# Will this change to a Trainium2 kernel pass its check?

The kernel runs 3 model parts in a row (bertb, ebf, cerebras) on the 8 cores of one Trainium2 chip. It is written with Tile and Bass and kept as a source tree under src/, which a build step joins into one file. The check builds it, runs it in the instruction-level simulator with the race detector on, and compares the outputs with a reference. The source before the change passes.

## The change

~~~diff
--- a/src/cerebras/attend.py
+++ b/src/cerebras/attend.py
@@ -33,6 +33,7 @@
         accumulate(nc, k.arena.bank(u, 128, 128), [(values(i), t["prob2T"][:, u, i, :]) for i in range(2)]).then_inc(s.pe, 1)
         nc.vector.wait_ge(s.pe, n.pe + 7 + u)
         nc.vector.tensor_copy(t["mix_own"][:, 128 * u : 128 * u + 128], k.arena.bank(u, 128, 128)).then_inc(s.dve, 1)
+    exchange.granted(k, "cer_free")
     for part, sem, dve in ((slice(0, 256), "mix2a", 11), (slice(256, 384), "mix2b", 12)):
         nc.gpsimd.wait_ge(s.dve, n.dve + dve)
         exchange.gather(k, t["mix_all"][:, :, part], t["mix_own"][:, part], sem, "R p f -> S p R f")
--- a/src/common/exchange.py
+++ b/src/common/exchange.py
@@ -5,6 +5,12 @@
     k.nc.gpsimd.remote_dma_broadcast_einops(out, in_, remote_sem=k.s.rx[sem], local_sem=k.s.tx, rearrange=pattern)
 def gather(k, out, in_, sem, pattern, **sizes):
     k.nc.gpsimd.remote_dma_broadcast_einops(out, in_, remote_sem=k.s.rx[sem], local_sem=k.s.tx, repeat=pattern, sizes=sizes or None)
+def grant(k, sem, pe=0, dve=0):
+    k.nc.gpsimd.wait_ge(k.s.pe, pe)
+    k.nc.gpsimd.wait_ge(k.s.dve, dve)
+    k.nc.gpsimd.remote_sem_update_broadcast(remote_sem=k.s.rx[sem], local_sem=k.s.granted)
+def granted(k, sem):
+    k.nc.gpsimd.wait_ge(k.s.rx[sem], ARRIVED)
 def arms(k):
     for arm in k.nc.gpsimd.switch_core_id(n=128):
         rank = arm.logical % N_CORE
@@ -25,6 +31,7 @@
     for arm in k.nc.gpsimd.switch_core_id(n=128):
         k.nc.gpsimd.wait_ge(k.s.sent, engines(arm.logical % N_CORE) * sends)
     k.nc.gpsimd.wait_ge(k.s.tx, ARRIVED * broadcasts)
+    k.nc.gpsimd.wait_ge(k.s.granted, ARRIVED * 3)
 def engines(rank):
     return 16 if rank < 4 else 8
 
--- a/src/common/sems.py
+++ b/src/common/sems.py
@@ -11,9 +11,10 @@
     rx: dict
     tx: object
     sent: object
+    granted: object
     done: object
 ATT = ("sc", "mx", "nm", "rw", "rc", "st", "ex", "av", "mv")
-RX = ("mix0a", "mix0b", "key0", "key1", "val0", "val1", "hand", "seg2", "mix2a", "mix2b", "row2a", "row2b", "sum2a", "sum2b", "out0", "out1", "out2a", "out2b")
+RX = ("mix0a", "mix0b", "key0", "key1", "val0", "val1", "hand", "seg2", "mix2a", "mix2b", "row2a", "row2b", "sum2a", "sum2b", "out0", "out1", "out2a", "out2b", "kv_free", "hand_free", "cer_free")
 FIRST = ("pid", "wk", "wq", "wv", "x0", "x1", "x2", "x3", "x4", "vec", "row", "rows0", "xpad", "own", "bcast", "bcast0", "pbpad", "row1", "row2", "vec2", "xs2", "ebf_bias0", "ebf_bias1")
 def alloc(tc):
     new = tc.alloc_semaphore
@@ -28,6 +29,7 @@
         rx={k: new(f"rx_{k}") for k in RX},
         tx=new("tx"),
         sent=new("sent"),
+        granted=new("granted"),
         done=new("done"),
     )
 
--- a/src/ebf/hand.py
+++ b/src/ebf/hand.py
@@ -22,6 +22,7 @@
     op.then_inc(s.pe, 1)
     nc.vector.wait_ge(s.pe, n.pe + 1)
     nc.vector.tensor_copy(t["hand_own"][:].rearrange("p c q -> p (c q)"), k.arena.bank16(0, 128, 6 * m)).then_inc(s.dve, 1)
+    exchange.granted(k, "hand_free")
     nc.gpsimd.wait_ge(s.dve, n.dve + 1)
     to, mine = t["hand_all"][:].rearrange("p r c q -> p r (c q)"), t["hand_own"][:].rearrange("p c q -> p (c q)")
     exchange.gather(k, to, mine, "hand", "R p f -> S p R f")
--- a/src/ebf/project.py
+++ b/src/ebf/project.py
@@ -44,6 +44,7 @@
 def send(k, n):
     nc, s, t = k.nc, k.s, k.t
     nc.gpsimd.wait_ge(s.tx, 32)
+    exchange.granted(k, "kv_free")
     for i in range(2):
         nc.gpsimd.wait_ge(s.dve, n.dve - 3 + i)
         nc.gpsimd.wait_ge(s.act, n.act - 3 + 2 * i)
--- a/src/schedule.py
+++ b/src/schedule.py
@@ -38,7 +38,7 @@
             n = bertb(k, pid)
             n = ebf(k, n, pid)
             cerebras(k, n, pid)
-        store(tc, outs, dram, t)
+        store(tc, outs, dram, t, pid)
 def first_loads(k):
     consts.load_id(k.nc, k.s, k.t)
     load.first_sync(k)
@@ -68,6 +68,7 @@
     ffn.residual(k)
     n = vec.transpose(nc, s, n, k.arena, t["vec_rows"], t["ident"], t["vec"], 4)
     n = ffn.project(k, n, padded)
+    exchange.grant(k, "kv_free", pe=n.pe)
     stream.load(nc, s, [u for u in k.u.values() if 0 < u.after <= ebf_plan.PE_ATTEND])
     n = norms.norm_a(k, n)
     n = taps.gate(k, n)
@@ -85,6 +86,7 @@
     n = taps.prob_rows(k, n)
     n = norms.norm_m0(k, n, bertb_plan.PE_END)
     output.send(k, n)
+    exchange.grant(k, "hand_free", dve=n.dve)
     n = gate.up(k, n)
     n = ebf_project.queries(k, n)
     queries = n
@@ -112,6 +114,7 @@
     n = fold.values(k, n, 1)
     n = hand.send(k, n, normed)
     n = fold.weights(k, n, "v", ebf_plan.PE_HAND + 1)
+    exchange.grant(k, "cer_free", dve=n.dve)
     ebf_output.send(k, n)
     exchange.collect(k, "out0", output.SENDS)
     return n
@@ -128,12 +131,11 @@
     for i in range(2):
         n = cer_mlp.total(k, n, i)
         cer_output.send(k, n, i)
-    for i in range(2):
         exchange.collect(k, "out2" + "ab"[i], 1)
     exchange.leave(k, 14, output.SENDS + ebf_output.SENDS + 2)
-def store(tc, outs, dram, t):
+def store(tc, outs, dram, t, pid):
     nc = tc.nc
-    with tc.If(nc.partition_id() == 0):
+    with tc.If(pid == 0):
         for i in range(2):
             nc.sync.dma_start(out=outs[i][:, :], in_=dram[f"y{i}"][:, :])
         for i in range(2):
~~~

## Review

The diff adds three grant semaphores (kv_free, hand_free, cer_free), a granted count of ARRIVED * 3, moves the out2 collects into the send loop, and passes pid to store. What order do the calls in src/schedule.py give in bertb, where the diff puts the kv_free grant?

~~~text
$ cat -n src/schedule.py | sed -n '1,80p'
1	from contextlib import ExitStack
2	from src.bertb import attend, ffn, load, norms, output, project
3	from src.bertb import plan as bertb_plan
4	from src.cerebras import attend as cer_attend
5	from src.cerebras import fold
6	from src.cerebras import load as cer_load
7	from src.cerebras import mlp as cer_mlp
8	from src.cerebras import out as cer_out
9	from src.cerebras import output as cer_output
10	from src.cerebras import plan as cer_plan
11	from src.cerebras import project as cer_project
12	from src.common import arena as A
13	from src.common import consts, exchange, sems, stream, vec
14	from src.common.kernel import Kernel
15	from src.common.types import BF16, Counts
16	from src.ebf import attend as ebf_attend
17	from src.ebf import gate, hand, merge, mlp, norm_in, taps
18	from src.ebf import load as ebf_load
19	from src.ebf import output as ebf_output
20	from src.ebf import plan as ebf_plan
21	from src.ebf import project as ebf_project
22	def run(tc, ins, outs):
23	    nc = tc.nc
24	    with ExitStack() as stack:
25	        arena = A.Arena(nc, stack)
26	        t = consts.tensors(arena) | bertb_plan.tensors(arena) | ebf_plan.tensors(arena) | cer_plan.tensors(arena)
27	        shapes = {"y0": [1280, 768], "y1": [768, 768], "y1_all": [256, 768], "xpad": [264, 768], "pbpad": [12, ebf_plan.PB]}
28	        dram = {name: nc.dram_tensor(f"{name}_rows", shape, BF16) for name, shape in shapes.items()}
29	        k = Kernel(nc, sems.alloc(tc), t, {}, arena, ins, dram)
30	        done = {(k.s.done, 1): [dram["y0"][:]], (k.s.done, 2): [dram["y1"][:]], (k.s.done, 3): [t["y2_all0"][:]]}
31	        rest = done[k.s.done, 4] = [x[:] for name, x in t.items() if name != "y2_all0"] + [arena.psum[:]]
32	        rest += [dram[x][:] for x in ("y1_all", "xpad", "pbpad")]
33	        with tc.tile_critical(name="stack", done=done):
34	            first_loads(k)
35	            pid = nc.sync.partition_id()
36	            k.u.update(stream.place(arena, bertb_plan.units(ins) + ebf_plan.units(ins, dram["pbpad"], pid) + cer_plan.units(ins, pid)))
37	            rest += [u.tensor[:] for u in k.u.values()]
38	            n = bertb(k, pid)
39	            n = ebf(k, n, pid)
40	            cerebras(k, n, pid)
41	        store(tc, outs, dram, t)
42	def first_loads(k):
43	    consts.load_id(k.nc, k.s, k.t)
44	    load.first_sync(k)
45	    load.first_act(k)
46	def bertb(k, pid):
47	    nc, s, t = k.nc, k.s, k.t
48	    n = consts.emit(nc, s, Counts(), t)
49	    load.first_pool(k)
50	    early = [u for u in k.u.values() if not u.after]
51	    stream.load(nc, s, early[:6])
52	    load.rows_sync(k)
53	    load.own_sync(k, pid)
54	    stream.load(nc, s, early[6:])
55	    vec.load(nc, s, k.ins, t["vec_rows"])
56	    cer_load.columns(k, pid)
57	    ebf_load.position_bias(k)
58	    n = project.frames(k, n)
59	    n = project.emit(k, n)
60	    n = ffn.pads(k, n)
61	    n = attend.emit(k, n)
62	    n = attend.send_segs(k, n)
63	    n = attend.send_rest(k, n)
64	    padded = n.pool
65	    n = ffn.zero_rows(k, n)
66	    load.late_sync(k)
67	    ebf_load.rows(k, n.pool)
68	    ffn.residual(k)
69	    n = vec.transpose(nc, s, n, k.arena, t["vec_rows"], t["ident"], t["vec"], 4)
70	    n = ffn.project(k, n, padded)
71	    stream.load(nc, s, [u for u in k.u.values() if 0 < u.after <= ebf_plan.PE_ATTEND])
72	    n = norms.norm_a(k, n)
73	    n = taps.gate(k, n)
74	    n = taps.merge(k, n)
75	    before_up = n
76	    ffn.up(k, n)
77	    n = ffn.down(k, before_up)
78	    n = norms.norm_m1(k, n, bertb_plan.PE_DOWN + 1)
79	    return taps.select(k, n)
80	def ebf(k, n, pid):
~~~

Lines 46 to 79 give the bertb order, and the diff puts the kv_free grant between ffn.project and the stream.load of line 71. The gated sends and collects lie after line 80. In which order do queries, the ebf sends, the grants and the cerebras steps follow?

~~~text
$ cat -n src/schedule.py | sed -n '80,145p'
80	def ebf(k, n, pid):
81	    n = norm_in.emit(k, n)
82	    n = ebf_project.keys(k, n)
83	    n = ebf_project.values(k, n)
84	    ebf_project.send(k, n)
85	    n = taps.prob_rows(k, n)
86	    n = norms.norm_m0(k, n, bertb_plan.PE_END)
87	    output.send(k, n)
88	    n = gate.up(k, n)
89	    n = ebf_project.queries(k, n)
90	    queries = n
91	    n = gate.scale(k, n)
92	    ebf_attend.begin(k, queries._replace(pe=n.pe))
93	    n = gate.gains(k, n)
94	    n = taps.late_pads(k, n)
95	    n = ebf_attend.emit(k, n)
96	    n = cer_load.zero(k, n)
97	    cer_load.rows(k, n, pid)
98	    stream.load(k.nc, k.s, [u for u in k.u.values() if u.after > ebf_plan.PE_ATTEND])
99	    n = merge.project(k, n)
100	    n = merge.emit(k, n)
101	    n = fold.bias_column(k, n)
102	    n = mlp.norm_m(k, n)
103	    normed = n.dve
104	    n = fold.keys_queries(k, n, 3)
105	    n = mlp.turn(k, n, normed)
106	    before_up = n
107	    mlp.up(k, n, n.dve)
108	    n = fold.weights(k, n, "kq", ebf_plan.PE_NORM_M + 1)
109	    n = mlp.down(k, before_up._replace(dve=n.dve))
110	    n = hand.norm_rows(k, n)
111	    normed = n.dve
112	    n = fold.values(k, n, 1)
113	    n = hand.send(k, n, normed)
114	    n = fold.weights(k, n, "v", ebf_plan.PE_HAND + 1)
115	    ebf_output.send(k, n)
116	    exchange.collect(k, "out0", output.SENDS)
117	    return n
118	def cerebras(k, n, pid):
119	    n = cer_load.masks(k, n)
120	    cer_load.residual(k, pid)
121	    n = cer_project.emit(k, n)
122	    n = cer_attend.emit(k, n)
123	    n = cer_out.emit(k, n)
124	    n = cer_mlp.norm_m(k, n)
125	    exchange.collect(k, "out1", ebf_output.SENDS)
126	    n = cer_mlp.up(k, n)
127	    n = cer_mlp.down(k, n)
128	    for i in range(2):
129	        n = cer_mlp.total(k, n, i)
130	        cer_output.send(k, n, i)
131	    for i in range(2):
132	        exchange.collect(k, "out2" + "ab"[i], 1)
133	    exchange.leave(k, 14, output.SENDS + ebf_output.SENDS + 2)
134	def store(tc, outs, dram, t):
135	    nc = tc.nc
136	    with tc.If(nc.partition_id() == 0):
137	        for i in range(2):
138	            nc.sync.dma_start(out=outs[i][:, :], in_=dram[f"y{i}"][:, :])
139	        for i in range(2):
140	            nc.sync.dma_start(out=outs[2][128 * i : 128 * i + 128, :], in_=t[f"y2_all{i}"][:])
~~~

The earlier lines left open how the exchange counts work. What are ARRIVED, arms, collect and leave in src/common/exchange.py, and which engine waits in each?

~~~text
$ cat -n src/common/exchange.py | sed -n '1,60p'
1	from concourse import replica_groups as groups
2	N_CORE = 8
3	ARRIVED = 16
4	def scatter(k, out, in_, sem, pattern):
5	    k.nc.gpsimd.remote_dma_broadcast_einops(out, in_, remote_sem=k.s.rx[sem], local_sem=k.s.tx, rearrange=pattern)
6	def gather(k, out, in_, sem, pattern, **sizes):
7	    k.nc.gpsimd.remote_dma_broadcast_einops(out, in_, remote_sem=k.s.rx[sem], local_sem=k.s.tx, repeat=pattern, sizes=sizes or None)
8	def arms(k):
9	    for arm in k.nc.gpsimd.switch_core_id(n=128):
10	        rank = arm.logical % N_CORE
11	        phys = groups.logical_to_physical_core_id(arm.logical - rank)
12	        to = type(arm.pa).from_phys(phys)
13	        mask = groups.get_dma_mask_from_physical(arm.pa.phys, phys)
14	        def send(out, in_, sem):
15	            k.nc.gpsimd.remote_dma(
16	                out_ap=out, in_ap=in_, remote_sem=k.s.rx[sem], local_sem=k.s.sent, pid=to.pnc, routing_id=to.rid, dma_engine_mask=mask
17	            )
18	        yield rank, send
19	def collect(k, sem, count):
20	    for arm in k.nc.gpsimd.switch_core_id(n=128):
21	        if arm.logical % N_CORE == 0:
22	            k.nc.gpsimd.wait_ge(k.s.rx[sem], count * sum(engines(r) for r in range(N_CORE)))
23	    k.nc.gpsimd.nop().then_inc(k.s.done, 1)
24	def leave(k, broadcasts, sends):
25	    for arm in k.nc.gpsimd.switch_core_id(n=128):
26	        k.nc.gpsimd.wait_ge(k.s.sent, engines(arm.logical % N_CORE) * sends)
27	    k.nc.gpsimd.wait_ge(k.s.tx, ARRIVED * broadcasts)
28	def engines(rank):
29	    return 16 if rank < 4 else 8
~~~

collect waits on rank 0 for all senders and every core's Pool then adds one to done; leave waits on sent and tx. Those lines did not show the grant primitive's semantics. Where does lib/ define remote_sem_update_broadcast?

~~~text
$ grep -rnE 'remote_sem_update|remote_dma_broadcast' lib/concourse
(library or docs, not printed)
~~~

The condition pid == 0 uses a value read on nc.sync alone, schedule.py line 35. What do the library files say of engines that a register value, partition id or condition belongs to?

~~~text
$ grep -rnE 'partition_id\(|not (loaded|available|defined) on|ScalarValue.*engines|tc\.If\(' lib/concourse
(library or docs, not printed)
~~~

The increment of a broadcast update is not yet shown. Where in lib/concourse/kernels/custom_comms are the expected remote and local counts of broadcast updates written?

~~~text
$ grep -rnE 'remote_sem_inc|remote_dma_broadcast_local_sem_inc|sem_update_broadcast|hostgen.*(queue|ring|order)' lib/concourse/kernels/custom_comms/integration.py
(library or docs, not printed)
~~~

Schedule line 70 places ffn.project before the kv_free grant on Pool and line 71 places stream.load after it. Which weights and Pool counts do the matmuls of src/bertb/ffn.py project wait for?

~~~text
$ cat -n src/bertb/ffn.py | sed -n '1,80p'
1	from src.bertb.config import LOC, WIDE
2	from src.bertb.plan import ATT, B_DOWN, B_O, PE_VEC
3	from src.common import stream
4	from src.common.mm import accumulate, pair
5	from src.common.types import ACT
6	from src.common.vec import column
7	COLS = (slice(0, 64), slice(64, WIDE))
8	ORDER = (1, 0)
9	def halves(k, i, bank):
10	    if i:
11	        return [pair(k.arena, bank, 128)[:, b] for b in range(2)]
12	    return [k.arena.bank(bank, 64, 384, row0=64 * b) for b in range(2)]
13	def pads(k, n):
14	    k.nc.gpsimd.wait_ge(k.s.pe, PE_VEC)
15	    for name in ("recv", "x1T", "hidT"):
16	        k.nc.gpsimd.memset(k.t[name][:, :, LOC:], 0.0).then_inc(k.s.pool, 1)
17	    return n._replace(pool=n.pool + 3)
18	def zero_rows(k, n):
19	    k.nc.gpsimd.memset(k.t["rows1"][:], 0.0).then_inc(k.s.pool, 1)
20	    return n._replace(pool=n.pool + 1)
21	def residual(k):
22	    nc, s, t = k.nc, k.s, k.t
23	    nc.tensor.wait_ge(s.first["own"], 64)
24	    nc.tensor.wait_ge(s.first["rows0"], 32)
25	    nc.tensor.wait_ge(s.att["mx"], ATT["mx"])
26	    for i in ORDER:
27	        rows, m = ((64, 64), (120, 128))[i]
28	        for b, ps in enumerate(halves(k, i, 2 * i)):
29	            part = slice(384 * b, 384 * b + 384)
30	            accumulate(nc, ps, [(t["ident"][0:rows, 0:m], t["own"][0:rows, i, part])], stop=False)
31	            accumulate(nc, ps, [(t["ones"][:, 0:m], t["rows0"][:, B_O + 384 * b : B_O + 384 * b + 384])], start=False, stop=False)
32	def project(k, n, pool):
33	    nc, s, t = k.nc, k.s, k.t
34	    wo = [k.u[f"bertb_wo{h}"] for h in range(2)]
35	    for w in wo:
36	        stream.arrived(nc.tensor, s, w)
37	    nc.tensor.wait_ge(s.pool, pool)
38	    for i in ORDER:
39	        nc.tensor.wait_ge(s.rx["mix0b" if i == 0 else "mix0a"], 16)
40	        for r in range(8):
41	            for b, ps in enumerate(halves(k, i, 2 * i)):
42	                w = wo[r % 2].tensor[:, r // 2, 384 * b : 384 * b + 384]
43	                op = accumulate(nc, ps, [(t["recv"][:, r, COLS[i]], w)], start=False, stop=r == 7)
44	        op.then_inc(s.pe, 1)
45	    return n._replace(pe=n.pe + 2)
46	def up(k, n):
47	    nc, s, t = k.nc, k.s, k.t
48	    nc.tensor.wait_ge(s.dve, n.dve)
49	    nc.tensor.wait_ge(s.act, n.act)
50	    for h in range(24):
51	        w = k.u[f"bertb_up{h // 6}"]
52	        if h % 6 == 0:
53	            stream.arrived(nc.tensor, s, w)
54	        ps, free = k.arena.bank(h % 4, 128, LOC), (s.act, n.act + h - 3) if h >= 4 else None
55	        weights = lambda c: w.tensor[:, c, 128 * (h % 6) : 128 * (h % 6) + 128]
56	        accumulate(nc, ps, [(weights(c), t["x1T"][:, c, 0:LOC]) for c in range(6)], after=free).then_inc(s.pe, 1)
57	        nc.scalar.wait_ge(s.pe, n.pe + h + 1)
58	        bias = t["vec"][:, column("bertb_b_up") + h : column("bertb_b_up") + h + 1]
59	        nc.scalar.activation(out=t["hidT"][:, h, 0:LOC], in_=ps, func=ACT.Gelu_apprx_tanh, bias=bias).then_inc(s.act, 1)
60	    return n._replace(pe=n.pe + 24, act=n.act + 24)
61	def down(k, n):
62	    nc, s, t = k.nc, k.s, k.t
63	    for i in ORDER:
64	        m = (64, 128)[i]
65	        for b, ps in enumerate(halves(k, i, 4 + 2 * i)):
66	            bias = t["rows0"][:, B_DOWN + 384 * b : B_DOWN + 384 * b + 384]
67	            accumulate(nc, ps, [(t["ones"][:, 0:m], bias)], stop=False)
68	            for c in range(3):
69	                accumulate(nc, ps[:, 128 * c : 128 * c + 128], [(t["x1T"][:, 3 * b + c, COLS[i]], t["ident"][:])], start=False, stop=False)
70	    for i in ORDER:
71	        for h in range(24):
72	            w = k.u[f"bertb_down{h // 6}"]
73	            if i == ORDER[0]:
74	                if h % 6 == 0:
75	                    stream.arrived(nc.tensor, s, w)
76	                nc.tensor.wait_ge(s.act, n.act + h + 1)
77	            for b, ps in enumerate(halves(k, i, 4 + 2 * i)):
78	                part = w.tensor[:, h % 6, 384 * b : 384 * b + 384]
79	                op = accumulate(nc, ps, [(t["hidT"][:, h, COLS[i]], part)], start=False, stop=h == 23)
80	            if h == 23 or (h % 6 == 5 and i == ORDER[1]):
~~~

Whether units loaded after the kv_free grant feed ffn.project is open. Which queue and which after count does src/common/stream.py use for each unit load?

~~~text
$ cat -n src/common/stream.py | sed -n '1,70p'
1	from typing import NamedTuple
2	from src.common.arena import BASE, N_SLOT, SLOT
3	from src.common.sems import N_LOAD
4	from src.common.types import BF16
5	class Unit(NamedTuple):
6	    name: str
7	    shape: list
8	    halves: list
9	    done: int
10	    third: tuple = ()
11	def by_chunks(source, k):
12	    rows = slice(None)
13	    return [((rows, slice(0, k)), source[:, 0:k]), ((rows, slice(k, None)), source[:, k:])]
14	class Placed(NamedTuple):
15	    name: str
16	    tensor: object
17	    number: int
18	    halves: list
19	    after: int
20	    third: tuple
21	def place(arena, units):
22	    out = {}
23	    for u, unit in enumerate(units):
24	        assert len(unit.halves) == 2, unit.name
25	        t = arena.place(unit.name, unit.shape, BF16, BASE + u % N_SLOT * SLOT)
26	        out[unit.name] = Placed(unit.name, t, u, unit.halves, units[u - N_SLOT].done if u >= N_SLOT else 0, unit.third)
27	    return out
28	def load(nc, s, units):
29	    for p in units:
30	        if p.after:
31	            nc.sync.wait_ge(s.pe, p.after)
32	        if p.number >= N_LOAD:
33	            nc.sync.wait_ge(s.load[p.number % N_LOAD], 32 * (p.number // N_LOAD))
34	        for index, source in p.halves:
35	            nc.sync.dma_start(out=p.tensor[index], in_=source).then_inc(s.load[p.number % N_LOAD], 16)
36	        if p.third:
37	            nc.sync.dma_start(out=p.tensor[p.third[0]], in_=p.third[1]).then_inc(s.first[p.name], 16)
38	def arrived(engine, s, p):
39	    engine.wait_ge(s.load[p.number % N_LOAD], 32 * (p.number // N_LOAD + 1))
40	    if p.third:
41	        engine.wait_ge(s.first[p.name], 16)
~~~

Loads run on nc.sync, stream.py lines 31 to 37. The moved collect makes rank 0 wait on Pool for out2a before the second half. Does total for i equal to 1 in src/cerebras/mlp.py put Pool work behind that wait which other cores need for out2a?

~~~text
$ cat -n src/cerebras/mlp.py | sed -n '44,105p'
44	        stream.arrived(nc.tensor, s, k.u[f"cerebras_up{b}"])
45	    for h in range(6):
46	        ps, free = k.arena.bank(1 + h % 4, 128, T), (s.act, n.act + h - 3) if h >= 4 else None
47	        w = lambda c: k.u[f"cerebras_up{c // 6}"].tensor[:, c % 6, 128 * h : 128 * h + 128]
48	        accumulate(nc, ps, [(w(c), t["h4T"][:, c, :]) for c in range(12)], after=free).then_inc(s.pe, 1)
49	        nc.scalar.wait_ge(s.pe, n.pe + h + 1)
50	        nc.scalar.activation(out=t["hid4T"][:, h, :], in_=ps, func=ACT.Gelu_apprx_tanh, bias=bias[h]).then_inc(s.act, 1)
51	    return n._replace(pe=n.pe + 6, act=n.act + 6)
52	def down(k, n):
53	    nc, s, t = k.nc, k.s, k.t
54	    nc.tensor.wait_ge(s.act, n.act)
55	    for b in range(2):
56	        stream.arrived(nc.tensor, s, k.u[f"cerebras_down{b}"])
57	    for i in range(2):
58	        hid = lambda h: t["hid4T"][:, h, 128 * i : 128 * i + 128]
59	        for j in range(4):
60	            w, ps = k.u[f"cerebras_down{j // 2}"].tensor, k.arena.bank(4 * i + j, 128, 384)
61	            accumulate(nc, ps, [(hid(h), w[:, h, 384 * (j % 2) : 384 * (j % 2) + 384]) for h in range(6)]).then_inc(s.pe, 1)
62	            dst = t["part"][:, i, 384 * j : 384 * j + 384]
63	            if j % 2:
64	                nc.scalar.wait_ge(s.pe, n.pe + 4 * i + j + 1)
65	                nc.scalar.copy(dst, ps).then_inc(s.act, 1)
66	            else:
67	                nc.vector.wait_ge(s.pe, n.pe + 4 * i + j + 1)
68	                nc.vector.tensor_copy(dst, ps).then_inc(s.dve, 1)
69	        nc.gpsimd.wait_ge(s.dve, n.dve + 2 * i + 2)
70	        nc.gpsimd.wait_ge(s.act, n.act + 2 * i + 2)
71	        exchange.scatter(k, t["sum_all"][:, :, i, :], t["part"][:, i, :], "sum2" + "ab"[i], "R p (S c) -> S p R c")
72	    return n._replace(pe=n.pe + 8, dve=n.dve + 4, act=n.act + 4)
73	def total(k, n, i):
74	    nc, s, t = k.nc, k.s, k.t
75	    ps = k.arena.bank(i, 128, COLS)
76	    nc.tensor.wait_ge(s.dve, n.dve)
77	    nc.tensor.wait_ge(s.act, n.act)
78	    bias = (t["ones"][:, 0:128], t["rows2"][:, B_DOWN : B_DOWN + COLS])
79	    accumulate(nc, ps, [(t["ident"][:], t["row_own"][:, i, 0:COLS]), bias], stop=False)
80	    warm(k, 2, (8, 4)[i])
81	    nc.tensor.wait_ge(s.rx["sum2" + "ab"[i]], 16)
82	    accumulate(nc, ps, [(t["ident"][:], t["sum_all"][:, r, i, :]) for r in range(8)], start=False).then_inc(s.pe, 1)
83	    nc.vector.wait_ge(s.pe, n.pe + 1)
84	    nc.vector.tensor_copy(t["y2"][0:64, i, :], ps[0:64]).then_inc(s.dve, 1)
85	    nc.scalar.wait_ge(s.pe, n.pe + 1)
86	    nc.scalar.copy(t["y2"][64:128, i, :], ps[64:128]).then_inc(s.act, 1)
87	    return n._replace(pe=n.pe + 1, dve=n.dve + 1, act=n.act + 1)
~~~

Both scatters of sum2 lie in down, mlp.py lines 69 to 71, before either total, and total names no Pool work, so the moved collect blocks no sum2 data. Which lines in src/ put work or waits on gpsimd?

~~~text
$ grep -rnE 'gpsimd|s\.pool|exchange\.(gather|scatter)' src
src/ebf/output.py:4:    k.nc.gpsimd.wait_ge(k.s.dve, n.dve)
src/ebf/output.py:5:    k.nc.gpsimd.wait_ge(k.s.act, n.act)
src/ebf/hand.py:7:    nc.gpsimd.wait_ge(s.tx, 96)
src/ebf/hand.py:8:    nc.gpsimd.wait_ge(s.dve, n.dve)
src/ebf/hand.py:9:    nc.gpsimd.wait_ge(s.act, n.act)
src/ebf/hand.py:10:    exchange.gather(k, k.dram["y1_all"][:, :], x, "seg2", "R p f -> S (R p) f")
src/ebf/hand.py:25:    nc.gpsimd.wait_ge(s.dve, n.dve + 1)
src/ebf/hand.py:27:    exchange.gather(k, to, mine, "hand", "R p f -> S p R f")
src/ebf/project.py:33:    nc.tensor.wait_ge(s.pool, n.pool)
src/ebf/project.py:46:    nc.gpsimd.wait_ge(s.tx, 32)
src/ebf/project.py:48:        nc.gpsimd.wait_ge(s.dve, n.dve - 3 + i)
src/ebf/project.py:49:        nc.gpsimd.wait_ge(s.act, n.act - 3 + 2 * i)
src/ebf/project.py:52:        exchange.gather(k, to, mine, f"key{i}", "R p f -> S p R f")
src/ebf/project.py:53:    nc.gpsimd.wait_ge(s.dve, n.dve)
src/ebf/project.py:54:    nc.gpsimd.wait_ge(s.act, n.act)
src/ebf/project.py:57:        exchange.gather(k, t["value_all"][:, :, part], t["value_own"][:, part], f"val{i}", "R (g i) f -> S (R i) g f", g=6)
src/ebf/merge.py:62:    nc.tensor.wait_ge(s.pool, n.pool)
src/ebf/gate.py:52:    nc.gpsimd.wait_ge(s.dve, n.dve + 4)
src/ebf/gate.py:53:    nc.gpsimd.tensor_tensor(t["var_g"][:, 1:2], t["var_g"][:, 0:1], t["par"][0:LOC, 4:5], ALU.pow).then_inc(s.pool, 1)
src/ebf/gate.py:54:    nc.vector.wait_ge(s.pool, n.pool + 1)
src/ebf/taps.py:5:    k.nc.gpsimd.wait_ge(k.s.dve, n.dve)
src/ebf/taps.py:6:    k.nc.gpsimd.wait_ge(k.s.pool, n.pool)
src/ebf/taps.py:8:    k.nc.gpsimd.tensor_scalar(b_q, b_q, 0.125, None, ALU.mult).then_inc(k.s.pool, 1)
src/ebf/taps.py:13:    k.nc.gpsimd.tensor_scalar(mid, mid, 1.0, None, ALU.add).then_inc(k.s.pool, 1)
src/ebf/taps.py:14:    k.nc.gpsimd.wait_ge(k.s.pool, n.pool + 1)
src/ebf/taps.py:18:    k.nc.gpsimd.memset(k.t["ones_f"][:], 1.0).then_inc(k.s.pool, 1)
src/ebf/taps.py:20:        k.nc.gpsimd.memset(k.t[name][..., first:], 0.0).then_inc(k.s.pool, 1)
src/ebf/taps.py:21:    k.nc.gpsimd.wait_ge(k.s.pool, n.pool + 4)
src/ebf/taps.py:22:    k.nc.gpsimd.tensor_copy(k.t["sel"][:, 0:OWN].rearrange("p (g q) -> p g q", g=3), own(k.t["ident"][0:LOC, 0:LOC])).then_inc(k.s.pool, 1)
src/ebf/taps.py:25:    k.nc.gpsimd.wait_ge(k.s.pool, n.pool)
src/ebf/taps.py:26:    k.nc.gpsimd.memset(k.t["prob"][96:128], 0.0).then_inc(k.s.pool, 1)
src/ebf/taps.py:27:    k.nc.gpsimd.wait_ge(k.s.pool, n.pool + 1)
src/ebf/taps.py:30:    k.nc.gpsimd.wait_ge(k.s.dve, n.dve)
src/ebf/taps.py:32:        k.nc.gpsimd.memset(k.t[name][:, :, OWN:], 0.0).then_inc(k.s.pool, 1)
src/ebf/taps.py:39:        k.nc.gpsimd.tensor_tensor(t[out][:, c], eye, tap.unsqueeze(2).broadcast_to(shape), ALU.mult).then_inc(k.s.pool, 1)
src/ebf/attend.py:70:    k.nc.scalar.wait_ge(k.s.pool, n.pool)
src/ebf/load.py:10:    nc.sync.wait_ge(s.pool, pool)
src/common/norm.py:15:    nc.gpsimd.wait_ge(s.dve, dve)
src/common/norm.py:16:    nc.gpsimd.tensor_scalar(col(VAR), col(VAR), eps, None, ALU.add).then_inc(s.pool, 1)
src/common/norm.py:17:    nc.gpsimd.wait_ge(s.pool, pool + 1)
(105 lines in all)
~~~

The grep pointed to lib/concourse/kernels/custom_comms/integration.py lines 415 to 427: what increments does a broadcast update make?

~~~text
$ cat -n lib/concourse/kernels/custom_comms/integration.py | sed -n '385,432p'
(library or docs, not printed)
~~~

Integration.py lines 415 to 427 show a signal that is asserted to be a broadcast trigger instruction, and a wait on its own local semaphore; they hold no gather. The engine question of pid is still open. An earlier grep pointed to lib/concourse/tile.py line 2711 for a Tile If on a register. Do those lines restrict such a register's engines?

~~~text
$ cat -n lib/concourse/tile.py | sed -n '2660,2730p'
(library or docs, not printed)
~~~

Tile.py lines 2705 to 2711 build an If from a slot index taken for an engine argument; they did not show the engine check of If, so pid stays open. Does the changed kernel pass?

## Verdict

1. The change adds three grant signals with Pool waits, moves each out2 collect directly behind its send, and branches the store on the pid read on nc.sync. No printed diff line removes a guarding wait.
2. Grant counts: integration.py lines 415 to 427 use the broadcast instruction and local increment for signals. Remote count 16 from eight cores is likely, not read; a smaller count would deadlock.
3. Grant order: each grant precedes its wait in Pool order (schedule.py lines 70/84, 87/113, 114/122). The kv_free grant waits for ffn.project, whose matmuls wait for loads on nc.sync (stream.py 31 to 37) and padded Pool work ahead of it. The cer_free grant waits for dve n.dve, as ebf/output.py line 4 does with the same n. For hand_free the DVE side of norm_m0 was not opened; a stall there is unlikely.
4. Separate granted and rx names keep tx at 14 broadcasts, so tx waits 32 and 96 keep their incrementers.
5. Collect: both sum2 scatters precede the totals (mlp.py 69 to 71), and total has no Pool work, so rank 0 blocks no data others need. done still reaches 3, then 4.
6. Heaviest open risk: If on a value of nc.sync alone. The store arm issues on nc.sync. The If is weighed as likely accepted.

Forecast: passes.

## The check

~~~text
tile_stack_bertb_ebf_cerebras.py: 43 modules, 2075 lines
Relative error of output 0 in the simulator: 3.541e-03
Relative error of output 1 in the simulator: 5.658e-03
Relative error of output 2 in the simulator: 6.468e-03
1 passed
~~~

## What the pass rests on

The check passed, so the If on pid and the signal counts held. In the changed src/cerebras/attend.py, where does the cer_free wait stand on Pool, and which Pool sends follow it in that function?

~~~text
$ cat -n src/cerebras/attend.py | sed -n '15,45p'
15	        nc.vector.wait_ge(s.pe, n.pe + u + 1)
16	        nc.vector.tensor_reduce(soft(u), k.arena.bank(u, 128, T), AX.X, ALU.max, negate=True).then_inc(s.dve, 1)
17	        nc.scalar.wait_ge(s.dve, n.dve + u + 1)
18	        nc.scalar.activation(out=t["prob2"][:, u, :], in_=k.arena.bank(u, 128, T), func=ACT.Exp, bias=soft(u), accum_out=soft(3 + u)).then_inc(s.act, 1)
19	    for u, (a, _) in enumerate(TILES):
20	        nc.vector.wait_ge(s.act, n.act + u + 1)
21	        nc.vector.reciprocal(soft(3 + u), soft(3 + u)).then_inc(s.dve, 1)
22	        nc.vector.wait_ge(s.dve, n.dve + 4 + 2 * u)
23	        nc.vector.tensor_scalar(t["prob2"][:, u, :], t["prob2"][:, u, :], soft(3 + u), None, ALU.mult).then_inc(s.dve, 1)
24	        nc.tensor.wait_ge(s.dve, n.dve + 5 + 2 * u)
25	        for i in range(2):
26	            op = nc.tensor.transpose(k.arena.bank16(5 + u, 128, 128, 128 * i), t["prob2"][:, u, 128 * i : 128 * i + 128], t["ident"][:])
27	        op.then_inc(s.pe, 1)
28	        nc.scalar.wait_ge(s.pe, n.pe + 4 + u)
29	        nc.scalar.copy(t["prob2T"][:, u].rearrange("p i q -> p (i q)"), k.arena.bank16(5 + u, 128, T)).then_inc(s.act, 1)
30	    for u, (a, _) in enumerate(TILES):
31	        nc.tensor.wait_ge(s.act, n.act + 4 + u)
32	        values = lambda i: t["vc"][:, i, 128 * a : 128 * a + 128]
33	        accumulate(nc, k.arena.bank(u, 128, 128), [(values(i), t["prob2T"][:, u, i, :]) for i in range(2)]).then_inc(s.pe, 1)
34	        nc.vector.wait_ge(s.pe, n.pe + 7 + u)
35	        nc.vector.tensor_copy(t["mix_own"][:, 128 * u : 128 * u + 128], k.arena.bank(u, 128, 128)).then_inc(s.dve, 1)
36	    exchange.granted(k, "cer_free")
37	    for part, sem, dve in ((slice(0, 256), "mix2a", 11), (slice(256, 384), "mix2b", 12)):
38	        nc.gpsimd.wait_ge(s.dve, n.dve + dve)
39	        exchange.gather(k, t["mix_all"][:, :, part], t["mix_own"][:, part], sem, "R p f -> S p R f")
40	    return n._replace(pe=n.pe + 9, dve=n.dve + 12, act=n.act + 6)
~~~

The grants and their waits must be listed in full before an order is chosen to break. Which lines in the changed src/ name a grant or a granted wait?

~~~text
$ grep -rnE grant src
src/ebf/hand.py:25:    exchange.granted(k, "hand_free")
src/ebf/project.py:47:    exchange.granted(k, "kv_free")
src/schedule.py:71:    exchange.grant(k, "kv_free", pe=n.pe)
src/schedule.py:89:    exchange.grant(k, "hand_free", dve=n.dve)
src/schedule.py:117:    exchange.grant(k, "cer_free", dve=n.dve)
src/common/exchange.py:8:def grant(k, sem, pe=0, dve=0):
src/common/exchange.py:11:    k.nc.gpsimd.remote_sem_update_broadcast(remote_sem=k.s.rx[sem], local_sem=k.s.granted)
src/common/exchange.py:12:def granted(k, sem):
src/common/exchange.py:34:    k.nc.gpsimd.wait_ge(k.s.granted, ARRIVED * 3)
src/common/sems.py:14:    granted: object
src/common/sems.py:32:        granted=new("granted"),
src/cerebras/attend.py:36:    exchange.granted(k, "cer_free")
~~~

A deadlock forecast needs to know who reads the data sent behind the cer_free wait. Which lines in src/ name mix_all, the destination of mix2a and mix2b?

~~~text
$ grep -rnE 'mix_all|mix2' src
src/common/sems.py:17:RX = ("mix0a", "mix0b", "key0", "key1", "val0", "val1", "hand", "seg2", "mix2a", "mix2b", "row2a", "row2b", "sum2a", "sum2b", "out0", "out1", "out2a", "out2b", "kv_free", "hand_free", "cer_free")
src/cerebras/plan.py:36:            ("mix_all", [128, 8, 384], BF16, 19712),
src/cerebras/attend.py:37:    for part, sem, dve in ((slice(0, 256), "mix2a", 11), (slice(256, 384), "mix2b", 12)):
src/cerebras/attend.py:39:        exchange.gather(k, t["mix_all"][:, :, part], t["mix_own"][:, part], sem, "R p f -> S p R f")
src/cerebras/out.py:16:        nc.tensor.wait_ge(s.rx["mix2a" if i == 0 else "mix2b"], 16)
src/cerebras/out.py:17:        heads = [(t["mix_all"][:, 2 * j + i, 128:256], w.tensor[:, 3 * j + 1, :]) for j in range(4)]
src/cerebras/out.py:18:        heads += [(t["mix_all"][:, r, 256 * i : 256 * i + 128], w.tensor[:, head_a(r), :]) for r in range(8)]
~~~

Attend.py line 36 puts the cer_free wait ahead of both mix2 gathers, and out.py line 16 shows PE waiting for mix2a and mix2b. Grep over src/ lists one cer_free grant, schedule.py line 117. Does the order of grant before wait decide liveness?

The order of grant before wait on each Pool queue is likely what keeps the kernel live. All eight cores issue the same cer_free grant and wait on Pool, and the cer_free wait at attend.py line 36 needs updates sent at schedule.py line 117. The patch moves that grant line behind cer_attend.emit, where n.dve stands for a later count, and changes no other line. Each core's Pool should then stop at its wait for rx_cer_free before it sends its own update, so the mix2 gathers are never sent and PE should stay at out.py line 16. The simulator should report a deadlock of the run.

~~~diff
--- a/src/schedule.py
+++ b/src/schedule.py
@@ -114,7 +114,6 @@
     n = fold.values(k, n, 1)
     n = hand.send(k, n, normed)
     n = fold.weights(k, n, "v", ebf_plan.PE_HAND + 1)
-    exchange.grant(k, "cer_free", dve=n.dve)
     ebf_output.send(k, n)
     exchange.collect(k, "out0", output.SENDS)
     return n
@@ -123,6 +122,7 @@
     cer_load.residual(k, pid)
     n = cer_project.emit(k, n)
     n = cer_attend.emit(k, n)
+    exchange.grant(k, "cer_free", dve=n.dve)
     n = cer_out.emit(k, n)
     n = cer_mlp.norm_m(k, n)
     exchange.collect(k, "out1", ebf_output.SENDS)
~~~

The build should pass; the run should then deadlock, with Pool waiting for the rx_cer_free semaphore to reach 16 at exchange.py line 13, and PE waiting for rx_mix2a.

~~~text
tile_stack_bertb_ebf_cerebras.py: 43 modules, 2075 lines
E   concourse.bass_interp.DeadlockException: Deadlock detected!
Core 6 deadlocked waiting for Sem165 (rx_cer_free), sem=0 is_ge 16 in I-4876
Core 6 deadlocked waiting for Sem169 (done), sem=1 is_ge 4 in I-6803:  SP EventSemaphore wait:S[DMAHW3_88]>=16 wait:S[done]>=4  layer=timed_kernel
Core 6 deadlocked waiting for Sem103 (dve), sem=188 is_ge 189 in I-4913
Core 6 deadlocked waiting for Sem101 (pe), sem=152 is_ge 153 in I-4911
Core 6 deadlocked waiting for Sem153 (rx_mix2a), sem=0 is_ge 16 in I-4898
(cores stuck: [0, 1, 2, 3, 4, 5, 6, 7]; every core's waits and its program are in check.log)
1 failed
~~~

## Why

The changed kernel passed. In src/schedule.py each grant stands ahead of its wait in Pool's order: kv_free before ebf_project.send, hand_free before hand.send, cer_free before cer_attend.emit. With the cer_free grant moved behind cer_attend.emit, where its dve count is a later one, each core's Pool meets the wait before its own grant. All eight cores stuck; core 6 stood at rx_cer_free with 0 of 16 and at rx_mix2a with 0 of 16, as both mix2 gathers in src/cerebras/attend.py follow that wait. That run bears out the order for cer_free alone; the other two grants, the moved out2 collect and the store's branch on pid are not isolated. To carry away: this kernel passed without grants and with each grant ahead of its wait on Pool, and deadlocked with the cer_free grant behind its wait.

Read before the verdict: src/schedule.py:1-80, src/schedule.py:80-145, src/common/exchange.py:1-60, src/bertb/ffn.py:1-80, src/common/stream.py:1-70, src/cerebras/mlp.py:44-105, lib/concourse/kernels/custom_comms/integration.py:385-432, lib/concourse/tile.py:2660-2730.
